# Will this change to a Trainium2 kernel pass its check?

The kernel runs 4 model parts in a row (deberta, vae, musicgen, opt350) on the 8 cores of one Trainium2 chip. It is written with Tile and Bass and kept as a source tree under src/, which a build step joins into one file. The check builds it, runs it in the instruction-level simulator with the race detector on, and compares the outputs with a reference. The source before the change passes.

## The change

~~~diff
--- a/src/common/exchange.py
+++ b/src/common/exchange.py
@@ -1,5 +1,8 @@
+from concourse import mybir
+from concourse.replica_groups import get_cc_xor_peer_info
 from src.common.kit import CORES
 GROUP = [list(range(CORES))]
+NODE = 128
 def gather(kit, dst, src, pattern):
     _broadcast(kit, dst, src, repeat=pattern)
 def scatter(kit, dst, src, pattern):
@@ -9,4 +12,24 @@
         (sem,) = cc.sems
         inc = cc.remote_dma_broadcast_einops(dst, src, remote_sem=sem, **how)
         cc.wait_inc(sem, inc, acquire=[dst])
+def to_root(kit, land, sends, stream):
+    with kit.tc.collective(replica_groups=GROUP, shared_outs=land, sems=1, stream=stream) as cc:
+        (sem,) = cc.sems
+        for arm in kit.tc.SwitchCoreId([mybir.EngineType.Pool], n=NODE):
+            rank = arm.logical % CORES
+            if rank:
+                to = get_cc_xor_peer_info(arm.logical, rank)
+                for dst, src in sends(rank):
+                    cc.remote_dma(
+                        dst, src, remote_sem=sem, pid=to.peer_pid, routing_id=to.peer_routing_id, dma_engine_mask=to.peer_dma_mask
+                    )
+            else:
+                cc.wait_entry_barrier(synchronizes=[])
+                peers = range(1, CORES)
+                engines = [get_cc_xor_peer_info(arm.logical ^ r, r).peer_dma_mask.bit_count() for r in peers]
+                cc.wait_inc(sem, sum(e * len(sends(r)) for e, r in zip(engines, peers)), acquire=land)
+def at_root(kit, emit):
+    for arm in kit.tc.SwitchCoreId([mybir.EngineType.SP], n=NODE):
+        if arm.logical % CORES == 0:
+            emit()
 
--- a/src/deberta/attention.py
+++ b/src/deberta/attention.py
@@ -28,11 +28,11 @@
         QT, KTt, T = (kit.state[n] for n in ("d_QT", "d_KT", "d_T"))
         t, rows, ps = h // 2, slice(64 * (h % 2), 64 * (h % 2) + 64), self.score[u % 2]
         ev.wait(kit.nc.tensor, "cm", u - 1)
+        q, j = QT[rows, t, 128 * m : 128 * m + 128], 1024 - 256 * m
         for c0, n in CHUNKS:
-            out = ps[:, c0 : c0 + n]
-            j = 1024 - 256 * m + c0
-            kit.nc.tensor.matmul(out, QT[rows, t, 128 * m : 128 * m + 128], KTt[rows, t, c0 : c0 + n], start=True, stop=False)
-            last = kit.nc.tensor.matmul(out, kit.anti[:], T[:, h, j : j + n], start=False, stop=True)
+            kit.nc.tensor.matmul(ps[:, c0 : c0 + n], q, KTt[rows, t, c0 : c0 + n], start=True, stop=False)
+        for c0, n in CHUNKS:
+            last = kit.nc.tensor.matmul(ps[:, c0 : c0 + n], kit.anti[:], T[:, h, j + c0 : j + c0 + n], start=False, stop=True)
         ev.mark("s", last)
     def turn(self, u):
         kit, ev = self.kit, self.ev
--- a/src/deberta/output.py
+++ b/src/deberta/output.py
@@ -1,31 +1,35 @@
 from src.common import exchange
 from src.common.kit import BF16
-from src.deberta.config import D, KT
+from src.deberta.config import KT
+def rows(kit):
+    nc, yT = kit.nc, kit.state["d_yT"]
+    cols = yT[:].rearrange("p k (hf c) -> p k hf c", hf=2)
+    y, small = kit.sb("d_yn"), kit.sb("d_ys")
+    for half in range(2):
+        at = slice(384 * half, 384 * half + 384)
+        ps = kit.bank(6, [128, 3, 128], BF16, "yT")
+        for j in range(3):
+            for hf in range(2):
+                nc.tensor.transpose(ps[64 * hf : 64 * hf + 64, j, :], cols[:, 3 * half + j, hf, 0:64], kit.ident[:])
+        nc.scalar.copy(y[:, at], ps[:].rearrange("p a b -> p (a b)"))
+        ps = kit.bank(7, [128, 2, 3, 128], BF16, "ysT")
+        for j in range(3):
+            for hf in range(2):
+                nc.tensor.transpose(ps[0:16, hf, j, :], cols[:, 3 * half + j, hf, 64:80], kit.ident[:])
+        nc.scalar.copy(small[0:16, :, at], ps[0:16].rearrange("p h a b -> p h (a b)"))
+    kit.state.update(d_yn=y, d_ys=small)
 def run(kit):
-    nc = kit.nc
-    yT = kit.state["d_yT"]
-    cols = yT[:].rearrange("p k (hf c) -> p k hf c", hf=2)
-    all_rows = []
-    for i, (c0, n) in enumerate(((0, 64), (64, 16))):
-        y = kit.sb("d_yn", copy=i)
-        for half in range(2):
-            ps = kit.bank(2 * i + half, [128, 3, 128], BF16, "yT")
-            for j in range(3):
-                for hf in range(2):
-                    at = slice(64 * hf, 64 * hf + n)
-                    nc.tensor.transpose(ps[at, j, :], cols[:, 3 * half + j, hf, c0 : c0 + n], kit.ident[:])
-            for hf in range(2 if n < 64 else 1):
-                at = slice(64 * hf, 64 * hf + n) if n < 64 else slice(0, 128)
-                nc.vector.tensor_copy(y[at, 384 * half : 384 * half + 384], ps[at].rearrange("p a b -> p (a b)"))
-        dst = nc.dram_tensor(f"y0_all{i}", [8, 2, n, D], BF16)
-        for hf in range(2):
-            exchange.gather(kit, dst[:, hf, :, :], y[64 * hf : 64 * hf + n, :], "R p c -> S R p c")
-        all_rows.append(dst)
-    out = kit.outs[0]
-    nc.sync.dma_start(out=out[256:1280, :].rearrange("(r hf p) c -> r hf p c", hf=2, p=64), in_=all_rows[0][:, :, :, :])
-    small = out[0:256, :].rearrange("(b hf r i) c -> b r hf i c", b=2, hf=2, r=4)
-    src = all_rows[1][:, :, :, :].rearrange("(b r) hf i c -> b r hf i c", b=2)
-    for b in range(2):
-        for r in range(4):
-            nc.scalar.dma_start(out=small[b, r], in_=src[b, r])
+    nc, y, small, out = kit.nc, kit.state["d_yn"], kit.state["d_ys"], kit.outs[0]
+    land, tiny = kit.sb("d_land"), kit.sb("d_tiny")
+    def sends(r):
+        return [(land[:, r, :], y[:]), (tiny[16 * r : 16 * r + 16], small[0:16])]
+    exchange.to_root(kit, [land[:], tiny[:]], sends, "y0")
+    def store():
+        nc.sync.dma_start(out=out[256:384, :], in_=y[:])
+        nc.sync.dma_start(out=out[384:1280, :].rearrange("(r p) c -> p r c", p=128), in_=land[:, 1:8, :])
+        lines = out[0:256, :].rearrange("(b hf q) c -> b q hf c", b=2, hf=2)
+        nc.sync.dma_start(out=lines[0, 0:16], in_=small[0:16])
+        nc.sync.dma_start(out=lines[0, 16:64], in_=tiny[16:64])
+        nc.sync.dma_start(out=lines[1], in_=tiny[64:128])
+    exchange.at_root(kit, store)
 
--- a/src/deberta/plan.py
+++ b/src/deberta/plan.py
@@ -38,7 +38,9 @@
         Buf("d_x1", (KT, COLS), BF16, "d_mix", "d_out"),
         Buf("d_hid", (FT, COLS), BF16, "d_ffn", "d_ffn"),
         Buf("d_yT", (KT, COLS), BF16, "d_ffn", "v_out"),
-        Buf("d_yn", (D,), BF16, "v_out", "end", copies=2),
-        Buf("z", (1024,), BF16, "end", "end"),
+        Buf("d_yn", (D,), BF16, "v_c1", "end"),
+        Buf("d_ys", (2, D), BF16, "v_c1", "end"),
+        Buf("d_land", (8, D), BF16, "v_c1", "end"),
+        Buf("d_tiny", (2, D), BF16, "v_c1", "end"),
     ]
 
--- a/src/musicgen/attention.py
+++ b/src/musicgen/attention.py
@@ -72,7 +72,7 @@
         accumulate(nc, ps[:], ((mixes[:, k, :], w[:, k, cols]) for k in range(KT)))
         nc.vector.tensor_add(out[:, cols], ps[:], x[:, 0:512] if twice else x[:, cols])
     return out
-def run(kit):
+def run(kit, between):
     st = kit.state
     x = rows_in(kit)
     hT = norm_T(kit, 0, x, 512, "g_a", "b_a")
@@ -83,10 +83,12 @@
     accumulate(kit.nc, ps[:], ((hT[:, k, :], st["m_wv"][:, k, :]) for k in range(KT)))
     kit.nc.scalar.copy(v[:], ps[:])
     mixes = attend(kit, 0, qT, kT, v, st["m_mask"][:])
+    between[0]()
     x = project(kit, 0, mixes, st["m_wo"], x, True)
     hT = norm_T(kit, 1, x, 1024, "g_c", "b_c")
     qT = kit.sb("m_qT")
     heads(kit, st["m_wcq"], hT, 2, qT, 0.125)
     mixes = attend(kit, 1, qT, st["m_ckT"], st["m_cv"], None)
+    between[1]()
     st["m_x"] = project(kit, 1, mixes, st["m_wco"], x, False)
 
--- a/src/musicgen/layer.py
+++ b/src/musicgen/layer.py
@@ -3,7 +3,7 @@
 def hand_over(kit):
     odd = kit.state["m_odd"] = kit.sb("m_odd")
     exchange.gather(kit, odd[0:64], kit.state["v_y1"][1::2, :], "R p c -> S p R c")
-def run(kit):
-    attention.run(kit)
+def run(kit, between):
+    attention.run(kit, between)
     ffn.run(kit)
 
--- a/src/schedule.py
+++ b/src/schedule.py
@@ -25,9 +25,8 @@
         o_load.constants(kit)
         m_load.memory(kit)
         o_load.turn_keys(kit)
-        m_layer.run(kit)
-        d_output.run(kit)
-        v_layer.store(kit)
+        d_output.rows(kit)
+        m_layer.run(kit, [lambda: d_output.run(kit), lambda: v_layer.store(kit)])
         o_attention.run(kit)
         o_ffn.run(kit)
 
--- a/src/vae/layer.py
+++ b/src/vae/layer.py
@@ -1,15 +1,16 @@
 from src.common import exchange
-from src.common.kit import BF16
 from src.vae import attention, conv
-from src.vae.config import C
 def run(kit):
     conv.run(kit)
     attention.qkv(kit)
     attention.turn_x2(kit)
     attention.attend(kit)
 def store(kit):
-    nc, y1 = kit.nc, kit.state["v_y1"]
-    dst = nc.dram_tensor("y1_all", [8, 128, C], BF16)
-    exchange.gather(kit, dst[:, :, :], y1[:], "R p c -> S R p c")
-    nc.sync.dma_start(out=kit.outs[1][:, :].rearrange("(r p) c -> r p c", p=128), in_=dst[:, :, :])
+    nc, y1, out = kit.nc, kit.state["v_y1"], kit.outs[1]
+    land = kit.sb("v_land")
+    exchange.to_root(kit, [land[:]], lambda r: [(land[:, r, :], y1[:])], "y1")
+    def emit():
+        nc.sync.dma_start(out=out[0:128, :], in_=y1[:])
+        nc.sync.dma_start(out=out[128:1024, :].rearrange("(r p) c -> p r c", p=128), in_=land[:, 1:8, :])
+    exchange.at_root(kit, emit)
 
--- a/src/vae/plan.py
+++ b/src/vae/plan.py
@@ -35,5 +35,6 @@
         Buf("v_st", (4,), F32, "v_attn", "v_attn"),
         Buf("v_mixT", (KT, 128), BF16, "v_attn", "v_out"),
         Buf("v_y1", (C,), BF16, "v_out", "end"),
+        Buf("v_land", (8, C), BF16, "v_out", "end"),
     ]
 
~~~

## Review

Nothing has been read yet. The diff replaces broadcasts to DRAM with sends to a root core, moves two outputs into the musicgen layer and adds four tiles. Which stages does src/schedule.py list, in which order, and what surrounds the moved calls?

~~~text
$ cat -n src/schedule.py | sed -n '1,60p'
1	from src.common import arena, consts, stream
2	from src.deberta import config as d_config, layer as d_layer, load as d_load, output as d_output, plan as d_plan
3	from src.musicgen import config as m_config, layer as m_layer, load as m_load, plan as m_plan
4	from src.opt350 import attention as o_attention, config as o_config, ffn as o_ffn, load as o_load, plan as o_plan
5	from src.vae import config as v_config, layer as v_layer, load as v_load, plan as v_plan
6	STAGES = [
7	    "d_load", "d_qkv", "d_attn", "d_mix", "d_ffn", "d_out", "v_c1", "v_c2", "v_qkv", "v_attn", "v_out",
8	    "m_self", "m_cross", "m_ffn", "o_qkv", "o_attn", "end",
9	]
10	def shard_spec():
11	    return {**d_config.SHARDS, **v_config.SHARDS, **m_config.SHARDS, **o_config.SHARDS}
12	def run(kit):
13	    bufs = consts.bufs(STAGES[0], STAGES[-1]) + d_plan.bufs() + v_plan.bufs() + m_plan.bufs() + o_plan.bufs()
14	    table = arena.plan(bufs, STAGES)
15	    sb_pool, ps_pool = arena.pools(kit.tc)
16	    with sb_pool as sb, ps_pool as ps:
17	        kit.arena = arena.Arena(kit.tc, sb, ps, table)
18	        consts.build(kit)
19	        loads = d_load.LOADS + v_load.LOADS + m_load.LOADS + m_load.LATE + o_load.LOADS
20	        kit.stream = stream.Stream(kit, loads)
21	        d_layer.run(kit)
22	        v_layer.run(kit)
23	        m_layer.hand_over(kit)
24	        kit.stream.issue("o_down")
25	        o_load.constants(kit)
26	        m_load.memory(kit)
27	        o_load.turn_keys(kit)
28	        m_layer.run(kit)
29	        d_output.run(kit)
30	        v_layer.store(kit)
31	        o_attention.run(kit)
32	        o_ffn.run(kit)
~~~

src/schedule.py lines 21-32 show the output calls after m_layer.run, and the change puts rows before it. How does the arena place a Buf, and how are shared bytes or banks ordered when the tile comes later?

~~~text
$ cat -n src/common/arena.py | sed -n '1,80p'
1	from dataclasses import dataclass
2	from concourse import mybir
3	import concourse.bass as bass
4	from src.common.kit import F32, P
5	LIMIT = 190 * 1024
6	ALIGN = 64
7	@dataclass
8	class Buf:
9	    name: str
10	    shape: tuple
11	    dtype: object
12	    first: str
13	    last: str
14	    copies: int = 1
15	    offset: int = -1
16	    def bytes(self):
17	        n = mybir.dt.size(self.dtype)
18	        for d in self.shape:
19	            n *= d
20	        return -(-n // ALIGN) * ALIGN
21	def plan(bufs, stages):
22	    at = {s: i for i, s in enumerate(stages)}
23	    placed = []
24	    for b in sorted(bufs, key=lambda b: (-b.bytes() * b.copies, at[b.first])):
25	        lo, hi, need = at[b.first], at[b.last], b.bytes() * b.copies
26	        assert lo <= hi, b.name
27	        busy = sorted((o.offset, o.offset + o.bytes() * o.copies) for o in placed if at[o.first] <= hi and at[o.last] >= lo)
28	        off = 0
29	        for s, e in busy:
30	            if off + need <= s:
31	                break
32	            off = max(off, e)
33	        b.offset = off
34	        placed.append(b)
35	    top = max(b.offset + b.bytes() * b.copies for b in placed)
36	    assert top <= LIMIT, f"SBUF plan needs {top} bytes of {LIMIT}"
37	    return {b.name: b for b in placed}
38	class Arena:
39	    def __init__(self, tc, sb_pool, ps_pool, table):
40	        self.tc, self.sb_pool, self.ps_pool, self.table = tc, sb_pool, ps_pool, table
41	        self.count = 0
42	    def sb(self, name, copy=0, shape=None, dtype=None):
43	        b = self.table[name]
44	        assert copy < b.copies
45	        self.count += 1
46	        return self.sb_pool.tile(
47	            [P, *(shape or b.shape)], dtype or b.dtype, name=f"{name}_{self.count}", offset=b.offset + copy * b.bytes()
48	        )
49	    def bank(self, first, shape, dtype=F32, name="ps"):
50	        self.count += 1
51	        return self.ps_pool.tile(list(shape), dtype, name=f"{name}_{self.count}", offset=first * 2048)
52	def pools(tc):
53	    return (
54	        tc.tile_pool(name="sb", bufs=1),
55	        tc.tile_pool(name="ps", bufs=1, space=bass.MemoryType.PSUM),
56	    )
~~~

arena.py lines 21-37 place each Buf by first fit, ordered by size, and test only stage overlap. What are the DeBERTa Bufs, sizes and lifetimes before the change?

~~~text
$ cat -n src/deberta/plan.py | sed -n '1,60p'
1	from src.common.arena import Buf
2	from src.common.kit import BF16, F32
3	from src.common.vectors import Pack, whole
4	from src.deberta.config import COLS, D, FF, FT, H, KB, KT, S, T_COLS
5	VECS = Pack("d_vecs", "d_load", "d_out", [
6	    ("q01", "deberta_b_q", 0, 1, 128, (0,)), ("q2", "deberta_b_q", 128, 1, 64, (0, 64)),
7	    ("k01", "deberta_b_k", 0, 1, 128, (0,)), ("k2", "deberta_b_k", 128, 1, 64, (0, 64)),
8	    ("v01", "deberta_b_v", 0, 1, 128, (0,)), ("v2", "deberta_b_v", 128, 1, 64, (0, 64)),
9	    whole("o", "deberta_b_o", KT), whole("g_a", "deberta_g_a", KT), whole("b_a", "deberta_b_a", KT),
10	    whole("up", "deberta_b_up", FT), whole("down", "deberta_b_down", KT), whole("g_m", "deberta_g_m", KT), whole("b_m", "deberta_b_m", KT),
11	])
12	def bufs():
13	    return VECS.bufs() + [
14	        Buf("d_xn", (D,), BF16, "d_load", "d_qkv", copies=KB),
15	        Buf("d_xT", (KT, S), BF16, "d_load", "d_qkv"),
16	        Buf("d_wq", (KT, 256), BF16, "d_load", "d_qkv"),
17	        Buf("d_wk", (KT, 256), BF16, "d_load", "d_qkv"),
18	        Buf("d_wv", (KT, 192), BF16, "d_load", "d_qkv"),
19	        Buf("d_T", (H, T_COLS), BF16, "d_load", "d_attn"),
20	        Buf("d_xo", (2, D), BF16, "d_load", "d_attn"),
21	        Buf("d_xoT", (KT, COLS), BF16, "d_load", "d_mix"),
22	        Buf("d_QT", (2, 640), BF16, "d_qkv", "d_attn"),
23	        Buf("d_KT", (2, S), BF16, "d_qkv", "d_attn"),
24	        Buf("d_V", (KB, 192), BF16, "d_qkv", "d_attn"),
25	        Buf("d_P", (S,), BF16, "d_attn", "d_attn", copies=3),
26	        Buf("d_neg", (S,), F32, "d_attn", "d_attn", copies=2),
27	        Buf("d_PT", (KB, 128), BF16, "d_attn", "d_attn", copies=2),
28	        Buf("d_st", (4,), F32, "d_attn", "d_attn", copies=4),
29	        Buf("d_send", (8, 2, 80), BF16, "d_attn", "d_mix"),
30	        Buf("d_recv", (8, 2, 80), BF16, "d_attn", "d_mix"),
31	        Buf("d_wo", (4, 2, D), BF16, "d_load", "d_mix"),
32	        Buf("d_up", (KT, FF), BF16, "d_load", "d_ffn"),
33	        Buf("d_down", (FT, D), BF16, "d_load", "d_ffn"),
34	        Buf("d_v", (KT, COLS), F32, "d_mix", "d_out"),
35	        Buf("d_vb", (KT, COLS), BF16, "d_mix", "d_out"),
36	        Buf("d_mean", (COLS,), F32, "d_mix", "d_out"),
37	        Buf("d_rstd", (COLS,), F32, "d_mix", "d_out"),
38	        Buf("d_x1", (KT, COLS), BF16, "d_mix", "d_out"),
39	        Buf("d_hid", (FT, COLS), BF16, "d_ffn", "d_ffn"),
40	        Buf("d_yT", (KT, COLS), BF16, "d_ffn", "v_out"),
41	        Buf("d_yn", (D,), BF16, "v_out", "end", copies=2),
42	        Buf("z", (1024,), BF16, "end", "end"),
43	    ]
~~~

plan.py line 40 keeps d_yT only to v_out. What are the MusicGen buffer sizes and first stages, in particular those allocated before rows?

~~~text
$ cat -n src/musicgen/plan.py | sed -n '1,45p'
1	from src.common.arena import Buf
2	from src.common.kit import BF16, F32
3	from src.common.vectors import Pack, whole
4	from src.musicgen.config import D, FT, KT, MEM, MT
5	VECS = Pack("m_vecs", "d_mix", "m_ffn", [whole(k, "musicgen_" + k, KT) for k in ("g_a", "b_a", "g_c", "b_c", "g_m", "b_m")])
6	def bufs():
7	    return VECS.bufs() + [
8	        *(Buf("m_w" + n, (KT, 128), BF16, "d_mix", "m_self") for n in ("q", "k", "v")),
9	        Buf("m_wo", (KT, D), BF16, "v_c1", "m_self"),
10	        Buf("m_wcq", (KT, 128), BF16, "d_mix", "m_cross"),
11	        Buf("m_wck", (MT, 128), BF16, "d_mix", "m_cross"),
12	        Buf("m_wcv", (MT, 128), BF16, "d_mix", "m_cross"),
13	        Buf("m_wco", (KT, D), BF16, "v_c1", "m_cross"),
14	        Buf("m_up", (KT, 512), BF16, "d_mix", "m_ffn"),
15	        Buf("m_down", (FT, D), BF16, "d_mix", "m_ffn"),
16	        Buf("m_mem", (MEM,), BF16, "d_mix", "m_self"),
17	        Buf("m_memT", (MT, 128), BF16, "v_c1", "m_self"),
18	        Buf("m_shift", (128,), BF16, "d_mix", "m_self"),
19	        Buf("m_mask", (128,), F32, "d_mix", "m_self"),
20	        Buf("m_odd", (8, 512), BF16, "v_out", "m_self"),
21	        Buf("m_x", (D,), F32, "m_self", "m_ffn", copies=2),
22	        Buf("m_n", (D,), BF16, "m_self", "m_ffn"),
23	        Buf("m_hT", (KT, 128), BF16, "m_self", "m_ffn"),
24	        Buf("m_st", (32,), F32, "m_self", "m_ffn", copies=4),
25	        Buf("m_mhalf", (1,), F32, "d_mix", "m_ffn"),
26	        Buf("m_qT", (128,), BF16, "m_self", "m_cross"),
27	        Buf("m_kT", (128,), BF16, "m_self", "m_cross"),
28	        Buf("m_v", (128,), BF16, "m_self", "m_cross"),
29	        Buf("m_ckT", (128,), BF16, "m_self", "m_cross"),
30	        Buf("m_cv", (128,), BF16, "m_self", "m_cross"),
31	        Buf("m_s", (2, 128), F32, "m_self", "m_cross"),
32	        Buf("m_P", (2, 128), BF16, "m_self", "m_cross"),
33	        Buf("m_PT", (2, 128), BF16, "m_self", "m_cross"),
34	        Buf("m_mixT", (128,), BF16, "m_self", "m_cross", copies=2),
35	        Buf("m_mixes", (8, 128), BF16, "m_self", "m_cross", copies=2),
36	        Buf("m_hid", (FT, 128), BF16, "m_ffn", "m_ffn"),
37	        Buf("m_part", (8, 128), F32, "m_ffn", "m_ffn"),
38	        Buf("m_parts", (8, 128), F32, "m_ffn", "m_ffn"),
39	        Buf("m_sum", (128,), BF16, "m_ffn", "m_ffn"),
40	        Buf("m_y2", (8, 128), BF16, "m_ffn", "o_qkv"),
41	    ]
~~~

Which numeric constants do the four config files set?

~~~text
$ grep -rnE '^[A-Z][A-Z_0-9, ]* = [^{]*$' src
src/opt350/config.py:2:B, D, FF, PAST = 24, 1024, 512, 128
src/opt350/config.py:3:KT, FT = D // 128, FF // 128
src/opt350/config.py:4:EPS = 0
src/opt350/plan.py:5:VECS = Pack("o_vecs", "v_attn", "end", [whole(k, "opt350_b_" + k, 1) for k in ("q", "k")] + [whole("b_up", "opt350_b_up", FT)] + [
src/opt350/load.py:13:LOADS = [Load("o_K", cache_parts("opt350_k_past")), Load("o_V", cache_parts("opt350_v_past"))]
src/deberta/config.py:1:S, D, FF = 1280, 768, 3072
src/deberta/config.py:2:H, E = 3, 64
src/deberta/config.py:3:KT, KB, FT = D // 128, S // 128, FF // 128
src/deberta/config.py:4:M = 5
src/deberta/config.py:5:COLS, HALF = 160, 80
src/deberta/config.py:6:T_COLS = S + 1024
src/deberta/config.py:7:EPS = 0
src/deberta/config.py:8:QUAD = ("core_b", "hbm")
src/deberta/plan.py:5:VECS = Pack("d_vecs", "d_load", "d_out", [
src/deberta/attention.py:6:CHUNKS = ((0, 512), (512, 512), (1024, 256))
src/deberta/attention.py:7:UNITS = [(h, m) for m in range(5) for h in (0, 1)] + [(2, m) for m in range(5)]
src/deberta/attention.py:8:N = len(UNITS)
src/deberta/attention.py:9:SPLIT = 3
src/deberta/attention.py:10:KINDS = ("s", "cm", "exp", "rc", "nrm", "t0", "t1", "e0", "e1", "pv", "oev")
src/deberta/load.py:50:LOADS = [Load("d_wo", wo_parts), tiles("d_up", "deberta_w_up", 1), tiles("d_down", "deberta_w_down", 6)]
src/musicgen/config.py:2:T, D, MEM, FF = 128, 1024, 768, 512
src/musicgen/config.py:3:H, E = 2, 64
src/musicgen/config.py:4:KT, MT, FT = D // 128, MEM // 128, FF // 128
src/musicgen/config.py:5:EPS = 1e-05
src/musicgen/config.py:6:HUGE = 3.0e38
src/musicgen/plan.py:5:VECS = Pack("m_vecs", "d_mix", "m_ffn", [whole(k, "musicgen_" + k, KT) for k in ("g_a", "b_a", "g_c", "b_c", "g_m", "b_m")])
src/musicgen/load.py:7:LOADS = [Load("m_mem", lambda ins: [((slice(None),), ins["musicgen_mem"][:, :])])]
src/musicgen/load.py:10:LATE = [tiles("m_wo", "musicgen_w_o"), tiles("m_wco", "musicgen_w_co")]
src/vae/config.py:1:C, KT, POS = 512, 4, 1024
src/vae/config.py:2:EPS = 1e-06
src/vae/config.py:3:SCALE = 0.044194174
src/vae/config.py:4:SUB = 2
src/vae/plan.py:5:VECS = Pack("v_vecs", "d_mix", "v_out", [whole(k, "vae_" + k, KT) for k in (
src/vae/load.py:29:LOADS = [Load("v_c1", conv_parts("vae_w_c1")), Load("v_c2", conv_parts("vae_w_c2"))]
src/schedule.py:6:STAGES = [
src/common/kit.py:3:BF16 = mybir.dt.bfloat16
src/common/kit.py:4:F32 = mybir.dt.float32
src/common/kit.py:5:ACT = mybir.ActivationFunctionType
src/common/kit.py:6:ALU = mybir.AluOpType
src/common/kit.py:7:AX = mybir.AxisListType
(51 lines in all)
~~~

The musicgen plan starts m_ckT and m_cv at m_self while d_yT ends at v_out. What is cols, and what are the OPT sizes for the layout?

~~~text
$ cat -n src/opt350/plan.py | sed -n '1,40p'
1	from src.common.arena import Buf
2	from src.common.kit import BF16, F32
3	from src.common.vectors import Pack, whole
4	from src.opt350.config import B, D, FF, FT, KT
5	VECS = Pack("o_vecs", "v_attn", "end", [whole(k, "opt350_b_" + k, 1) for k in ("q", "k")] + [whole("b_up", "opt350_b_up", FT)] + [
6	    whole(k, "opt350_" + k, KT) for k in ("b_o", "g_a", "b_a", "b_down", "g_m", "b_m")])
7	def bufs():
8	    cols = (KT, B)
9	    return VECS.bufs() + [
10	        *(Buf("o_w" + n, (KT, 128), BF16, "v_attn", "o_qkv") for n in ("q", "k", "v")),
11	        Buf("o_wo", (KT, D), BF16, "v_attn", "o_attn"),
12	        Buf("o_up", (KT, FF), BF16, "v_attn", "end"),
13	        Buf("o_down", (FT, D), BF16, "v_attn", "end"),
14	        Buf("o_bv", (128,), BF16, "v_attn", "o_qkv"),
15	        Buf("o_K", (B, 128), BF16, "v_attn", "m_cross"),
16	        Buf("o_V", (B, 128), BF16, "v_attn", "o_attn"),
17	        Buf("o_KT", (B, 129), BF16, "m_self", "o_attn"),
18	        Buf("o_Q", (B, 64), BF16, "v_attn", "o_attn"),
19	        Buf("o_vs", (128,), BF16, "v_attn", "o_attn"),
20	        Buf("o_diag", (B, 2), BF16, "v_attn", "o_attn"),
21	        Buf("o_new", (B, 2), BF16, "o_attn", "o_attn"),
22	        Buf("o_xT", cols, BF16, "o_qkv", "end"),
23	        Buf("o_P", (129,), BF16, "o_attn", "o_attn"),
24	        Buf("o_PT", (64,), BF16, "o_attn", "o_attn"),
25	        Buf("o_st", (4,), F32, "o_attn", "o_attn"),
26	        Buf("o_pn", (1,), F32, "o_attn", "o_attn"),
27	        Buf("o_mixT", (B,), BF16, "o_attn", "o_attn"),
28	        Buf("o_mixes", (8, B), BF16, "o_attn", "o_attn"),
29	        Buf("o_v", cols, F32, "o_attn", "end", copies=2),
30	        Buf("o_vb", cols, BF16, "o_attn", "end", copies=2),
31	        Buf("o_ln", (2, B), F32, "o_attn", "end", copies=2),
32	        Buf("o_x1", cols, BF16, "o_attn", "end"),
33	        Buf("o_hf", (FT, B), F32, "o_attn", "end"),
34	        Buf("o_hid", (FT, B), BF16, "o_attn", "end"),
35	        Buf("o_part", cols, F32, "o_attn", "end"),
36	        Buf("o_parts", (8, *cols), F32, "o_attn", "end"),
37	        Buf("o_y3T", cols, BF16, "end", "end"),
38	        Buf("o_y3", (D,), BF16, "end", "end"),
39	    ]
~~~

Where does lib/ define the collective, its stream argument, wait_entry_barrier, remote_dma and SwitchCoreId?

~~~text
$ grep -rnE 'def (collective|wait_entry_barrier|remote_dma|wait_inc|SwitchCoreId|get_cc_xor_peer_info|remote_dma_broadcast_einops)|class (SwitchCoreId|.*[Cc]ollective.*)' lib/concourse
(library or docs, not printed)
~~~

The grep listed lib/concourse/tile.py lines 1108 and 1200. What does remote_dma add?

~~~text
$ cat -n lib/concourse/tile.py | sed -n '1108,1187p'
(library or docs, not printed)
~~~

Same file at line 2623. What does SwitchCoreId do to its arms, and which tiles may be made or used inside?

~~~text
$ cat -n lib/concourse/tile.py | sed -n '2623,2702p'
(library or docs, not printed)
~~~

The earlier grep pointed to lib/concourse/replica_groups.py line 551. Does the peer lookup take a core and an XOR, and is the mask symmetric with what the root counts?

~~~text
$ cat -n lib/concourse/replica_groups.py | sed -n '505,584p'
(library or docs, not printed)
~~~

The peer lookup at replica_groups.py 551-565 takes a logical core and an XOR, matching both sides of to_root. The first-fit rule puts d_yT at 122880 to 124800, shared from m_self on with m_mixes alone if the sizes read are right. Which tiles and banks does m_load.memory take before rows?

~~~text
$ cat -n src/musicgen/load.py | sed -n '1,60p'
1	from src.common.consts import diagonal
2	from src.common.kit import ALU, BF16
3	from src.common.matmul import accumulate
4	from src.common.stream import Load, tiles
5	from src.musicgen.config import HUGE, MT
6	from src.musicgen.plan import VECS
7	LOADS = [Load("m_mem", lambda ins: [((slice(None),), ins["musicgen_mem"][:, :])])]
8	LOADS += [tiles("m_w" + n, "musicgen_w_" + n) for n in ("q", "k", "v", "ck", "cv", "cq")]
9	LOADS += [tiles("m_up", "musicgen_w_up"), tiles("m_down", "musicgen_w_down")]
10	LATE = [tiles("m_wo", "musicgen_w_o"), tiles("m_wco", "musicgen_w_co")]
11	def constants(kit):
12	    nc = kit.nc
13	    VECS.load(kit, nc.gpsimd, 7)
14	    shift, mask, mhalf = kit.sb("m_shift"), kit.sb("m_mask"), kit.sb("m_mhalf")
15	    diagonal(nc, shift[:], 64, -1, 128)
16	    nc.gpsimd.memset(mask[:], HUGE)
17	    nc.gpsimd.affine_select(out=mask[:], in_=mask[:], pattern=[[-1, 128]], base=0, channel_multiplier=1, compare_op=ALU.is_ge, fill=-HUGE)
18	    nc.vector.memset(mhalf[:], -0.5)
19	    kit.state.update(m_shift=shift, m_mask=mask, m_mhalf=mhalf)
20	def memory(kit):
21	    nc, mem = kit.nc, kit.state["m_mem"]
22	    ps = kit.bank(6, [128, MT, 128], BF16, "memT")
23	    for k in range(MT):
24	        nc.tensor.transpose(ps[:, k, :], mem[:, 128 * k : 128 * k + 128], kit.ident[:])
25	    memT = kit.sb("m_memT")
26	    nc.vector.tensor_copy(memT[:], ps[:])
27	    ckT, cv = kit.sb("m_ckT"), kit.sb("m_cv")
28	    ps = kit.bank(6, [128, 128], name="ck")
29	    accumulate(nc, ps[:], ((kit.state["m_wck"][:, k, :], memT[:, k, :]) for k in range(MT)))
30	    nc.scalar.copy(ckT[:], ps[:])
31	    ps = kit.bank(7, [128, 128], name="cv")
32	    accumulate(nc, ps[:], ((memT[:, k, :], kit.state["m_wcv"][:, k, :]) for k in range(MT)))
33	    nc.scalar.copy(cv[:], ps[:])
34	    kit.state.update(m_ckT=ckT, m_cv=cv)
~~~

memory takes banks 6 and 7 and m_memT, m_ckT, m_cv. In which order does the attention run take its tiles and banks around the two between calls?

~~~text
$ cat -n src/musicgen/attention.py | sed -n '1,80p'
1	from src.common import exchange, norms
2	from src.common.kit import ACT, ALU, AX, BF16
3	from src.common.matmul import accumulate
4	from src.musicgen.config import EPS, KT
5	from src.musicgen.plan import VECS
6	def rows_in(kit):
7	    nc, odd = kit.nc, kit.state["m_odd"]
8	    ps = kit.bank(0, [128, 512], name="x")
9	    nc.tensor.matmul(ps[:], kit.ident[0:64, :], odd[0:64, 0, :], start=True, stop=False)
10	    nc.tensor.matmul(ps[:], kit.state["m_shift"][0:64, :], odd[0:64, 1, :], start=False, stop=True)
11	    x = kit.sb("m_x")
12	    nc.vector.tensor_copy(x[:, 0:512], ps[:])
13	    return x
14	def norm_T(kit, i, x, width, gain, bias):
15	    nc = kit.nc
16	    n = kit.sb("m_n")
17	    norms.rows(kit, x[:, :width], n[:, :width], kit.sb("m_st", copy=i), EPS, kit.state["m_mhalf"][:])
18	    hT = kit.sb("m_hT")
19	    tiles = width // 128
20	    ps = kit.bank(1, [128, tiles, 128], BF16, "nT")
21	    for k in range(tiles):
22	        nc.tensor.transpose(ps[:, k, :], n[:, 128 * k : 128 * k + 128], kit.ident[:])
23	    for k in range(KT):
24	        g, b = VECS.column(kit, gain, k), VECS.column(kit, bias, k)
25	        if k % 2:
26	            nc.scalar.activation(hT[:, k, :], ps[:, k % tiles, :], ACT.Identity, bias=b, scale=g)
27	        else:
28	            nc.vector.tensor_scalar(hT[:, k, :], ps[:, k % tiles, :], g, b, ALU.mult, ALU.add)
29	    return hT
30	def heads(kit, w, hT, bank, out, scale=None):
31	    ps = kit.bank(bank, [128, 128], name="qk")
32	    accumulate(kit.nc, ps[:], ((w[:, k, :], hT[:, k, :]) for k in range(KT)))
33	    if scale is None:
34	        kit.nc.scalar.copy(out[:], ps[:])
35	    else:
36	        kit.nc.vector.tensor_scalar_mul(out[:], ps[:], scale)
37	def attend(kit, i, qT, kT, v, mask):
38	    nc = kit.nc
39	    s = kit.bank(4, [128, 2, 512], name="s")
40	    for h in range(2):
41	        r = slice(64 * h, 64 * h + 64)
42	        nc.tensor.matmul(s[:, h, 0:128], qT[r, :], kT[r, :], start=True, stop=True)
43	    st, prob = kit.sb("m_st", copy=2 + i), kit.sb("m_P")
44	    scores = s[:, :, 0:128]
45	    if mask is not None:
46	        masked = kit.sb("m_s")
47	        nc.vector.tensor_tensor(masked[:], scores, mask.unsqueeze(1).to_broadcast([128, 2, 128]), ALU.min)
48	        scores = masked[:]
49	    nc.vector.tensor_reduce(st[:, 0:2], scores, AX.X, ALU.max, negate=True)
50	    for h in range(2):
51	        nc.scalar.activation(prob[:, h, :], scores[:, h, :], ACT.Exp, bias=st[:, h : h + 1], accum_out=st[:, 2 + h : 3 + h])
52	    nc.vector.reciprocal(st[:, 4:6], st[:, 2:4])
53	    nc.vector.tensor_mul(prob[:], prob[:], st[:, 4:6].unsqueeze(2).to_broadcast([128, 2, 128]))
54	    ps = kit.bank(2, [128, 2, 128], BF16, "pT")
55	    for h in range(2):
56	        nc.tensor.transpose(ps[:, h, :], prob[:, h, :], kit.ident[:])
57	    PT = kit.sb("m_PT")
58	    nc.vector.tensor_copy(PT[:], ps[:])
59	    o = kit.bank(3, [128, 128], name="o")
60	    for h in range(2):
61	        nc.tensor.matmul(o[64 * h : 64 * h + 64, :], v[:, 64 * h : 64 * h + 64], PT[:, h, :], start=True, stop=True)
62	    mixT, mixes = kit.sb("m_mixT", copy=i), kit.sb("m_mixes", copy=i)
63	    nc.vector.tensor_copy(mixT[:], o[:])
64	    exchange.gather(kit, mixes[:], mixT[:], "R p c -> S p R c")
65	    return mixes
66	def project(kit, i, mixes, w, x, twice):
67	    nc = kit.nc
68	    out = kit.sb("m_x", copy=1 - i)
69	    for half in range(2):
70	        ps = kit.bank(6 + half, [128, 512], name="wo")
71	        cols = slice(512 * half, 512 * half + 512)
72	        accumulate(nc, ps[:], ((mixes[:, k, :], w[:, k, cols]) for k in range(KT)))
73	        nc.vector.tensor_add(out[:, cols], ps[:], x[:, 0:512] if twice else x[:, cols])
74	    return out
75	def run(kit):
76	    st = kit.state
77	    x = rows_in(kit)
78	    hT = norm_T(kit, 0, x, 512, "g_a", "b_a")
79	    qT, kT, v = kit.sb("m_qT"), kit.sb("m_kT"), kit.sb("m_v")
80	    heads(kit, st["m_wq"], hT, 2, qT, 0.125)
~~~

Open remain the limit on semaphores and Pool registers for streams y0 and y1, the comparison of outputs on cores other than root, and the handling of root's acquire across arms. Does the changed kernel pass the check?

## Verdict

1. The change sends DeBERTa and VAE rows to logical core 0 over streams y0 and y1, stores there, moves rows before m_layer.run, and splits the score matmuls.
2. Late d_yT read: memory takes m_ckT and m_cv first. By arena.py 21-37, d_yT (1920 bytes, stages d_ffn to v_out) lands at 122880-124800. o_KT lies at 90112-96320; m_mixes at 122880-126976 covers that range in m_self and m_cross and is taken after rows (attention.py 62). Closed.
3. Capacity: the 1536-byte tiles reach 180224; the smaller ones likely stay below 194560 (arena.py 5).
4. Count: root and sender call the lookup of replica_groups.py 551-565 with the same pair of cores, so they get the same mask; the root counts its set bits once per send, with two sends per peer for y0.
5. Values: partition 16r+i matches the former b, hf, r, i order; land[:, r] matches row 256+128r+p.
6. Scores: CHUNKS occupy separate banks, and last still ends the unit. Closed.
7. Open: semaphore and register limits for two more streams, whether only root's outputs are compared, and waits across SwitchCoreId arms on root's acquire. The last weighs most; by tile.py 2646-2658, Tile keeps the order of accesses to its context's pool tiles (their dram_disjoint_views excepted) across arms, and the join raises each semaphore lane to its largest value over the arms, so it likely holds.

Forecast: passes.

## The check

~~~text
tile_stack_deberta_vae_musicgen_opt350.py: 39 modules, 1356 lines
Relative error of output 0 in the simulator: 3.257e-03
Relative error of output 1 in the simulator: 3.987e-03
Relative error of output 2 in the simulator: 4.709e-03
Relative error of output 3 in the simulator: 1.062e-02
1 passed
~~~

## What the pass rests on

The verdict's run answered that question: the changed kernel passes, with all four outputs close to the reference, though a pass does not show why. The root's store of d_land depends on arrivals that wait_inc ties to land and tiny. What does the check report when stream y0 no longer acquires land, while tiny and v_land stay acquired?

In to_root of src/common/exchange.py, acquire=land makes the root's later reads of the received tiles wait for the peers' arrivals. The patch keeps the last tile of the list: tiny for stream y0 and v_land for y1. The store of land[:, 1:8, :] in src/deberta/output.py then has no wait for the seven peers' rows. It comes before the stores of tiny in the source, so their wait likely does not protect it, and the SP DMA can read d_land before those rows have been written.

~~~diff
--- a/src/common/exchange.py
+++ b/src/common/exchange.py
@@ -27,7 +27,7 @@
                 cc.wait_entry_barrier(synchronizes=[])
                 peers = range(1, CORES)
                 engines = [get_cc_xor_peer_info(arm.logical ^ r, r).peer_dma_mask.bit_count() for r in peers]
-                cc.wait_inc(sem, sum(e * len(sends(r)) for e, r in zip(engines, peers)), acquire=land)
+                cc.wait_inc(sem, sum(e * len(sends(r)) for e, r in zip(engines, peers)), acquire=land[-1:])
 def at_root(kit, emit):
     for arm in kit.tc.SwitchCoreId([mybir.EngineType.SP], n=NODE):
         if arm.logical % CORES == 0:
~~~

Bad read: the simulator likely stops on worker 1, where the DMA that stores d_land to output 0 reads bytes which no write through that tile has filled; a data race on the same bytes is the second possibility.

~~~text
tile_stack_deberta_vae_musicgen_opt350.py: 39 modules, 1356 lines
E   concourse.bass_interp.WorkerRaceCondition: Worker process crashed during simulation: 1 (exit code 1)
E   Worker 1 raised bass_rust.RaceCondition: Multi-core race on d_land_252_2318: prior op issued by core 1, current op issued by core 0 (detected on core 0)
E   READ(d_land_252_2318) without proper synchronization with prior op WRITE(d_land_252_2318) that updates collective_7_88 to 16, but this READ only waited on collective_7_88 >= 0. The current op is SDMA packets on HWDGE queue of SP (qSPDynamicHW) engines 0,1,2,3,4,5,6,7,8,9,10,11,12,13,14,15 (#65 on engine 0).
E   Prior Instruction I-2334 :  PL RemoteDMAHostgenTriggerAnt wait:S[monotonic_254]>=R[Pool_monotonic_254_cnt] out=[dt.bfloat16@d_land_252_2318_set+768:[[6144, 128], [1, 768]]] in=[dt.bfloat16@d_yn_225_2198_set:[[768, 128], [1, 768]]] local_sem_update=SyncUpdate(sync_type='semaphore', id=143, ant_name='DMAHOSTGEN3_88', update_mode='sem-add-imm', update_value=16, update_reg=None) dma_engine_masks=[65535] alu_ops=[0] n_srcs=[1] n_dsts=[1] dst_core_ids=[4] dst_routing_ids=[0] dst_write_sems=[119] dst_write_sem_names=['collective_7_88'] src_core_ids=[256] src_read_sems=[256] src_read_sem_names=['']  layer=timed_kernel
E   Current Instruction I-2582 :  SP DMACopy wait:S[DMAHW2_88]>=144 out=[dt.bfloat16@out_0_set+294912:[[768, 128], [98304, 7], [1, 768]]] in=[dt.bfloat16@d_land_252_2318_set+768:[[6144, 128], [768, 7], [1, 768]]] queue=qSPDynamicHW mode=Copy oob_is_err=True cce_op=AluOpType.bypass single_packet=False ant_dge_precooked=True  update:S[DMAHW2_88]+=16 layer=timed_kernel
E   Prior WRITE AP: PhysicalAccessPattern(ap=[[6144, 128], [1, 768]], offset=768, dtype=dt.bfloat16, dynamic_ap_info=None, memref='d_land_252_2318', memsetref='d_land_252_2318_set', shape_register=None, bass_ap=None)
E   Current READ AP: PhysicalAccessPattern(ap=[[6144, 128], [768, 7], [1, 768]], offset=768, dtype=dt.bfloat16, dynamic_ap_info=None, memref='d_land_252_2318', memsetref='d_land_252_2318_set', shape_register=None, bass_ap=None)
E   Shadow view of prior WRITE:1431
E   Shadow view of current READ:1518
E   Prior Instruction Traceback:
E     File "test_sim_stack_deberta_vae_musicgen_opt350.py", line 1161, in test_tile_stack_deberta_vae_musicgen_opt350
E       _rtest()
E     File "test_sim_stack_deberta_vae_musicgen_opt350.py", line 867, in test_tile_stack_deberta_vae_musicgen_opt350
E       _ret = tile_stack_deberta_vae_musicgen_opt350_kernel(tc, ins, outs)
E     File "src/main.py:6, in tile_stack_deberta_vae_musicgen_opt350_kernel
E       schedule__run(common_kit__Kit(tc, ins, outs))
E     File "src/schedule.py:29, in schedule__run
E       musicgen_layer__run(kit, [lambda: deberta_output__run(kit), lambda: vae_layer__store(kit)])
E     File "src/musicgen/layer.py:7, in musicgen_layer__run
E       musicgen_attention__run(kit, between)
E     File "src/musicgen/attention.py:86, in musicgen_attention__run
E       between[0]()
E     File "src/schedule.py:29, in <lambda>
E       musicgen_layer__run(kit, [lambda: deberta_output__run(kit), lambda: vae_layer__store(kit)])
E     File "src/deberta/output.py:26, in deberta_output__run
E       common_exchange__to_root(kit, [land[:], tiny[:]], sends, "y0")
E     File "src/common/exchange.py:23, in common_exchange__to_root
E       cc.remote_dma(
E     File "concourse/tile.py", line 1128, in remote_dma
E   Current Instruction Traceback:
E     File "test_sim_stack_deberta_vae_musicgen_opt350.py", line 1161, in test_tile_stack_deberta_vae_musicgen_opt350
E       _rtest()
E     File "test_sim_stack_deberta_vae_musicgen_opt350.py", line 867, in test_tile_stack_deberta_vae_musicgen_opt350
E       _ret = tile_stack_deberta_vae_musicgen_opt350_kernel(tc, ins, outs)
E     File "src/main.py:6, in tile_stack_deberta_vae_musicgen_opt350_kernel
E       schedule__run(common_kit__Kit(tc, ins, outs))
E     File "src/schedule.py:29, in schedule__run
E       musicgen_layer__run(kit, [lambda: deberta_output__run(kit), lambda: vae_layer__store(kit)])
E     File "src/musicgen/layer.py:7, in musicgen_layer__run
...
E       emit()
E     File "src/deberta/output.py:29, in store
E       nc.sync.dma_start(out=out[384:1280, :].rearrange("(r p) c -> p r c", p=128), in_=land[:, 1:8, :])
E   caused by RuntimeError: in instruction I-2582: OpDebugInfo(OpDebugInfoData { op_name: None, tensorizer_id: None, filename: Some("tile_stack_deberta_vae_musicgen_opt350.py"), lineno: Some(805), bass_funcname: Some("deberta_output__run.<locals>.store"), kernel_name: Some("test_tile_stack_deberta_vae_musicgen_opt350:timed_kernel"), 
1 failed
~~~

## Why

In to_root of src/common/exchange.py, wait_inc names both land and tiny in acquire= for stream y0. The changed kernel passed with that list. With acquire=land[-1:], which leaves d_land out, the run ended in RaceCondition: the SP DMA that stores d_land in src/deberta/output.py had waited on collective_7_88 >= 0 only, while the write issued by core 1 raises it to 16. The runs do not isolate the placement of d_yT, the increment count, the entry wait or the SwitchCoreId arms.

The forecast of the try slipped in putting a bad read first and a data race second; the race detector reported the missing order.

In these runs, the receives of src/common/exchange.py passed with every destination named in acquire=, before and after the change, and the one that omitted d_land raced.

Read before the verdict: src/schedule.py:1-60, src/common/arena.py:1-80, src/deberta/plan.py:1-60, src/musicgen/plan.py:1-45, src/opt350/plan.py:1-40, lib/concourse/tile.py:1108-1187, lib/concourse/tile.py:2623-2702, lib/concourse/replica_groups.py:505-584, src/musicgen/load.py:1-60, src/musicgen/attention.py:1-80.
